# Will this change to a Trainium2 kernel pass its check?

The kernel runs 3 model parts in a row (bertl, mixerl, mpt1b) on the 8 cores of one Trainium2 chip. It is written with Tile and Bass and kept as a source tree under src/, which a build step joins into one file. The check builds it, runs it in the instruction-level simulator with the race detector on, and compares the outputs with a reference. The source before the change passes.

## The change

~~~diff
--- a/src/common/exchange.py
+++ b/src/common/exchange.py
@@ -10,20 +10,27 @@
     def __exit__(self, *exc):
         assert exc[0] or self.n == len(self.cc.sems), (self.name, self.n)
         return self.guard.__exit__(*exc)
-    def take(self):
+    def group(self, n):
         self.n += 1
-        return self.cc.sems[self.n - 1]
-    def _send(self, out, in_, hold, **word):
-        sem = self.take()
-        inc = self.cc.remote_dma_broadcast_einops(out, in_, remote_sem=sem, **word)
-        if hold is not None:
-            self.cc.wait_inc(sem, inc, acquire=[out], block_collective=hold)
-        return sem, inc, out
-    def landed(self, send):
-        sem, inc, out = send
-        self.cc.wait_inc(sem, inc, acquire=[out], block_collective=True)
-    def scatter(self, out, in_, pattern, hold=False, **sizes):
-        return self._send(out, in_, hold, rearrange=pattern, sizes=sizes or None)
-    def gather(self, out, in_, pattern, hold=False, **sizes):
-        return self._send(out, in_, hold, repeat=pattern, sizes=sizes or None)
+        return Group(self.cc.sems[self.n - 1], n)
+    def _send(self, out, in_, hold, group, **word):
+        group = group or self.group(1)
+        inc = self.cc.remote_dma_broadcast_einops(out, in_, remote_sem=group.sem, **word)
+        if group.add(inc, [out]) and hold is not None:
+            self.cc.wait_inc(group.sem, group.total, acquire=group.outs, block_collective=hold)
+        return group
+    def landed(self, group):
+        self.cc.wait_inc(group.sem, group.total, acquire=group.outs, block_collective=True)
+    def scatter(self, out, in_, pattern, hold=False, group=None, **sizes):
+        return self._send(out, in_, hold, group, rearrange=pattern, sizes=sizes or None)
+    def gather(self, out, in_, pattern, hold=False, group=None, **sizes):
+        return self._send(out, in_, hold, group, repeat=pattern, sizes=sizes or None)
+class Group:
+    def __init__(self, sem, n):
+        self.sem, self.left, self.total, self.outs = sem, n, 0, []
+    def add(self, inc, outs):
+        self.left -= 1
+        self.total += inc
+        self.outs += outs
+        return self.left == 0
 
--- a/src/common/home.py
+++ b/src/common/home.py
@@ -2,17 +2,18 @@
 from concourse.replica_groups import get_cc_xor_peer_info
 from src.common.layout import CORES
 ARMS = 128
-def send(k, link, dst, src, own=()):
-    sem, total = link.take(), 0
+def send(k, link, dst, src, own=(), group=None):
+    group, other = group or link.group(1), range(1, CORES)
     for arm in k.tc.SwitchCoreId([mybir.EngineType.Pool], n=ARMS):
-        rank = arm.logical % CORES
-        if rank:
-            peer = get_cc_xor_peer_info(arm.logical, rank)
-            link.cc.remote_dma(dst(rank), src, remote_sem=sem, pid=peer.peer_pid, routing_id=peer.peer_routing_id, dma_engine_mask=peer.peer_dma_mask)
+        peer = {r: get_cc_xor_peer_info(arm.logical, r) for r in other}
+        if rank := arm.logical % CORES:
+            to = peer[rank]
+            link.cc.remote_dma(dst(rank), src, remote_sem=group.sem, pid=to.peer_pid, routing_id=to.peer_routing_id, dma_engine_mask=to.peer_dma_mask)
         else:
-            total = sum(bin(get_cc_xor_peer_info(arm.logical, r).peer_dma_mask).count("1") for r in range(1, CORES))
-            link.cc.wait_inc(sem, total, acquire=[dst(r) for r in range(1, CORES)])
+            inc, outs = sum(bin(p.peer_dma_mask).count("1") for p in peer.values()), [dst(r) for r in other]
+            if group.left == 1:
+                link.cc.wait_inc(group.sem, group.total + inc, acquire=group.outs + outs)
             for out, in_ in own:
                 k.nc.gpsimd.dma_start(out=out, in_=in_)
-    return total
+    group.add(inc, outs)
 
--- a/src/common/output.py
+++ b/src/common/output.py
@@ -11,9 +11,9 @@
         k.nc.sync.dma_start(out=k.outs[i][rows_, :], in_=k.every[i][rows_, :])
 def _y2(k, g, cols):
     return (t[128 * g : 128 * g + 128, cols].rearrange("(j r q) c -> j r q c", r=8, q=8) for t in (k.every[2], k.outs[2]))
-def send_piece(k, link, g, n, mine):
+def send_piece(k, link, g, n, mine, group):
     dst, out = _y2(k, g, slice(512 * n, 512 * n + 512))
-    home.send(k, link, lambda r: dst[:, r], mine[:], own=[(out[j, 0], mine[8 * j : 8 * j + 8, :]) for j in range(2)])
+    home.send(k, link, lambda r: dst[:, r], mine[:], own=[(out[j, 0], mine[8 * j : 8 * j + 8, :]) for j in range(2)], group=group)
 def store_pieces(k, g, cols, split):
     src, out = _y2(k, g, cols)
     with k.tc.If((k.pid_both if split else k.pid) == 0):
--- a/src/schedule.py
+++ b/src/schedule.py
@@ -48,8 +48,8 @@
 def down(k, w, hid, j, part):
     k.stream.drip()
     mlp.down(k, k.a[w], k.a[hid], j, k.a[part])
-def send_part(k, link, dst, src):
-    link.scatter(k.a[dst][:], k.a[src][:], "R (S q) n -> S (R q) n", S=8)
+def send_part(k, link, dst, src, group=None):
+    link.scatter(k.a[dst][:], k.a[src][:], "R (S q) n -> S (R q) n", group=group, S=8)
 def first_link(k):
     a = k.a
     with Link(k, "attention", 4, [a[n][:] for n in ("recvA", "recvB", "allxA0", "allxA1")]) as link:
@@ -74,7 +74,7 @@
 def second_link(k):
     a = k.a
     outs = [a[n][:] for n in ("allxB", *(f"rp{j}" for j in range(6)), "ht", "ot")]
-    with Link(k, "tokens", 11, [*outs, k.every[0][0:768, :]]) as link:
+    with Link(k, "tokens", 8, [*outs, k.every[0][0:768, :]]) as link:
         mpt1b_loads.up(k)
         for j in range(6):
             for m in range(2 * j, 2 * j + 2) if j < 2 else ():
@@ -82,20 +82,22 @@
             if j == 0:
                 outproj.flip_b(k)
                 link.gather(a["allxB"][:], a["x1TB"][:], "R p k t -> S p R k t")
+                early = link.group(4)
                 consts.columns(k, "vecs1", "cols1", 6)
                 consts.selectors(k)
                 residual.keep(k, "B")
             down(k, "wd", f"hidA{j // 3}", j % 3, f"part{j}")
-            send_part(k, link, f"rp{j}", f"part{j}")
+            send_part(k, link, f"rp{j}", f"part{j}", early if j < 4 else None)
         for m in range(2):
             up(k, "wu", "allxB", "hidB", m, "bertl")
         secondnorm.add_kept(k, "A")
         for tiles in ([0, 1, 2, 3], [4], [5]):
             secondnorm.add_up(k, "A", tiles)
         secondnorm.second_norm(k, "A")
+        tokennorm.norm(k)
+        sent = link.scatter(a["ht"][:], a["h"][:], "R (j q) (S c) -> S (R q) j c", hold=None, S=8, q=16)
         rows_out(k, link, 0, 0, 3, a["y0A"][0:48])
-        tokennorm.norm(k)
-        link.scatter(a["ht"][:], a["h"][:], "R (j q) (S c) -> S (R q) j c", hold=True, S=8, q=16)
+        link.landed(sent)
         rows_out(k, link, 0, 3, 6, a["y0A"][48:96])
         for m in range(2, 4):
             up(k, "wu", "allxB", "hidB", m, "bertl")
@@ -109,7 +111,7 @@
 def third_link(k):
     a = k.a
     outs = ("alln0", "alln1", *(f"mrp{j}" for j in range(6)), *(f"rp{j}" for j in range(6, 10)), "palln")
-    with Link(k, "channels", 15, [*(a[n][:] for n in outs), k.every[0][768:1280, :], k.every[1][0:512, :]]) as link:
+    with Link(k, "channels", 9, [*(a[n][:] for n in outs), k.every[0][768:1280, :], k.every[1][0:512, :]]) as link:
         for j in (8, 9):
             down(k, "wd", "hidB", j - 6, f"part{j}")
         channelnorm.norm(k)
@@ -119,9 +121,11 @@
             link.gather(a[f"alln{c}"][:], a[f"n1T{c}"][:], "R p k t -> S p R k t", hold=True)
         channelnorm.keep(k)
         warm(k, 20, 0)
+        behind = link.group(4)
         for j in range(6, 10):
-            send_part(k, link, f"rp{j}", f"part{j}")
+            send_part(k, link, f"rp{j}", f"part{j}", behind)
         mpt1b_loads.down(k)
+        early = link.group(3)
         folds, copies = iter(range(16)), iter(range(6))
         def unit(name, n_folds):
             if isinstance(name, tuple):
@@ -129,7 +133,7 @@
             else:
                 down(k, "cwd", f"mhid{name // 4}", name % 4, f"mpart{name}")
                 if name < 4:
-                    send_part(k, link, f"mrp{name}", f"mpart{name}")
+                    send_part(k, link, f"mrp{name}", f"mpart{name}", early if name < 3 else None)
             for j in islice(copies, 1):
                 copy_out(k, 0, j)
             for _ in range(n_folds):
@@ -144,13 +148,15 @@
         secondnorm.add_kept(k, "B")
         secondnorm.add_up(k, "B", [6, 7, 8, 9])
         finish.finish(k, 0, lambda made: norm.norm(k, made))
-        rows_out(k, link, 1, 0, 4, a["y1"][0:64])
         unit(4, 0)
         unit(5, 0)
         norm.flip(k)
-        link.gather(a["palln"][:], a["pnT"][:], "R p k t -> S p R k t", hold=True)
+        sent = link.gather(a["palln"][:], a["pnT"][:], "R p k t -> S p R k t", hold=None)
+        rows_out(k, link, 1, 0, 4, a["y1"][0:64])
+        link.landed(sent)
+        last = link.group(2)
         for j in (4, 5):
-            send_part(k, link, f"mrp{j}", f"mpart{j}")
+            send_part(k, link, f"mrp{j}", f"mpart{j}", last)
         mpt1b_finish.odd_rows(k)
         secondnorm.second_norm(k, "B")
         rows_out(k, link, 0, 6, 10, a["y0B"][:])
@@ -158,7 +164,7 @@
 def fourth_link(k):
     a = k.a
     copies = iter([*((1, j) for j in range(4)), *((0, j) for j in range(6, 10)), (1, 4), (1, 5)])
-    with Link(k, "mpt", 17, [a[f"prp{i}"][:] for i in range(8)] + [k.every[1][512:768, :], k.every[2][:, :]]) as link:
+    with Link(k, "mpt", 13, [a[f"prp{i}"][:] for i in range(8)] + [k.every[1][512:768, :], k.every[2][:, :]]) as link:
         for m in range(8):
             k.stream.drip()
             mlp.up(k, a[f"pwu{m // 4}"], a["palln"], a["phid"], m, None, 0, wm=m % 4)
@@ -166,19 +172,20 @@
             if m == 3:
                 finish.finish(k, 1)
                 rows_out(k, link, 1, 4, 6, a["y1"][64:96])
+        stored = [link.group(3), link.group(3), link.group(1), link.group(1)]
         for i, (g, n) in enumerate(mpt1b.PIECES):
             if i in (1, 2):
                 copy_out(k, *next(copies))
             mlp.down(k, a[f"pwd{n}"], a["phid"], g, a[f"ppart{i}"])
             link.scatter(a[f"prp{i}"][:], a[f"ppart{i}"][:], "R (S x) n -> S (R x) n", S=8)
             if i >= mpt1b.LAG:
-                finish_piece(k, link, i - mpt1b.LAG)
+                finish_piece(k, link, i - mpt1b.LAG, stored)
         for i in range(len(mpt1b.PIECES) - mpt1b.LAG, len(mpt1b.PIECES)):
-            finish_piece(k, link, i)
-def finish_piece(k, link, i):
+            finish_piece(k, link, i, stored)
+def finish_piece(k, link, i, stored):
     g, n = mpt1b.PIECES[i]
     mpt1b_finish.finish(k, i)
-    send_piece(k, link, g, n, k.a[f"y2_{i}"])
+    send_piece(k, link, g, n, k.a[f"y2_{i}"], stored[g + (2 if n == 3 else 0)])
     if n >= 2:
         store_pieces(k, g, slice(0, 1536) if n == 2 else slice(1536, 2048), split=(g, n) != (0, 2))
 
~~~

## Review

The change groups several sends on one semaphore and moves waits. This opens lines 1 to 80 of the schedule: in which order do the sends, waits and readers of the received tiles stand, and do the counts passed to Link match?

~~~text
$ cat -n src/schedule.py | sed -n '1,80p'
1	from itertools import islice
2	from concourse.mybir import EngineType
3	from src.bertl import config as bertl
4	from src.bertl import loads as bertl_loads
5	from src.bertl import outproj, residual, secondnorm
6	from src.bertl import plan as bertl_plan
7	from src.bertl.attention import group_a, group_b
8	from src.common import consts, mlp, plan, rows, stream
9	from src.common.arena import Arena, plan_of
10	from src.common.ctx import BF, Ctx
11	from src.common.exchange import Link
12	from src.common.output import copy_out, rows_out, send_piece, store_pieces
13	from src.common.section import Sems
14	from src.common.warm import warm
15	from src.mixerl import channelnorm, finish, tokenmix, tokennorm
16	from src.mixerl import config as mixerl
17	from src.mixerl import loads as mixerl_loads
18	from src.mixerl import plan as mixerl_plan
19	from src.mpt1b import config as mpt1b
20	from src.mpt1b import finish as mpt1b_finish
21	from src.mpt1b import fold, norm
22	from src.mpt1b import loads as mpt1b_loads
23	from src.mpt1b import plan as mpt1b_plan
24	def run(tc, ins, outs):
25	    k = Ctx(tc, ins, outs)
26	    k.a = Arena(tc.nc, plan_of([plan.PLAN, bertl_plan.PLAN, mixerl_plan.PLAN, mpt1b_plan.PLAN]))
27	    k.sems, k.stream = Sems(tc), stream.Stream(k)
28	    k.every = [tc.nc.dram_tensor(f"every{i}", list(o.shape), BF) for i, o in enumerate(outs)]
29	    with tc.manual_schedule():
30	        tc.nc.scalar.preload_act_table_set("natural_log_exp_and_others")
31	        bertl_loads.head(k)
32	        rows.table(k)
33	        consts.matrices(k)
34	        bertl_loads.value_bias(k)
35	        consts.other_heads(k)
36	        bertl_loads.own_rows(k)
37	        bertl_loads.rest(k)
38	        bertl_loads.vectors(k, "vecs1", mixerl.VECS)
39	        mixerl_loads.weights(k)
40	        first_link(k)
41	        second_link(k)
42	        third_link(k)
43	        fourth_link(k)
44	def up(k, w, x, hid, m, layer):
45	    k.stream.drip()
46	    cols, col = ("cols0", bertl.COL["b_up"]) if layer == "bertl" else ("cols1", mixerl.COL["b_c0up"])
47	    mlp.up(k, k.a[w], k.a[x], k.a[hid], m, k.a[cols], col)
48	def down(k, w, hid, j, part):
49	    k.stream.drip()
50	    mlp.down(k, k.a[w], k.a[hid], j, k.a[part])
51	def send_part(k, link, dst, src):
52	    link.scatter(k.a[dst][:], k.a[src][:], "R (S q) n -> S (R q) n", S=8)
53	def first_link(k):
54	    a = k.a
55	    with Link(k, "attention", 4, [a[n][:] for n in ("recvA", "recvB", "allxA0", "allxA1")]) as link:
56	        group_a(k)
57	        k.pid = k.nc.sync.partition_id()
58	        k.pid_both = k.nc.partition_id([EngineType.SP, EngineType.Activation])
59	        link.scatter(a["recvA"][:], a["mixA"][:], "R p S t -> S p R t")
60	        warm(k, 8, 3)
61	        outproj.project_a(k)
62	        group_b(k, lambda k: outproj.flip(k, "A"))
63	        first = link.gather(a["allxA0"][:], a["x1TA"][:, 0], "R p k t -> S p R k t", hold=None)
64	        link.scatter(a["recvB"][:], a["mixB"][:], "R p S t -> S p R t")
65	        k.nc.scalar.preload_act_table_set("gelu_apprx_tanh_and_others")
66	        residual.keep(k, "A")
67	        warm(k, 12, 0)
68	        link.landed(first)
69	        link.gather(a["allxA1"][:], a["x1TA"][:, 1], "R p k t -> S p R k t", hold=True)
70	        for m in range(3):
71	            up(k, "wu", "allxA0", "hidA0", m, "bertl")
72	        outproj.project_b(k)
73	        up(k, "wu", "allxA0", "hidA0", 3, "bertl")
74	def second_link(k):
75	    a = k.a
76	    outs = [a[n][:] for n in ("allxB", *(f"rp{j}" for j in range(6)), "ht", "ot")]
77	    with Link(k, "tokens", 11, [*outs, k.every[0][0:768, :]]) as link:
78	        mpt1b_loads.up(k)
79	        for j in range(6):
80	            for m in range(2 * j, 2 * j + 2) if j < 2 else ():
~~~

The rest of the second link and the third and fourth links lie after line 80 of the schedule: which readers of the received tiles follow which sends there?

~~~text
$ cat -n src/schedule.py | sed -n '81,160p'
81	                up(k, "wu", "allxA1", "hidA1", m, "bertl")
82	            if j == 0:
83	                outproj.flip_b(k)
84	                link.gather(a["allxB"][:], a["x1TB"][:], "R p k t -> S p R k t")
85	                consts.columns(k, "vecs1", "cols1", 6)
86	                consts.selectors(k)
87	                residual.keep(k, "B")
88	            down(k, "wd", f"hidA{j // 3}", j % 3, f"part{j}")
89	            send_part(k, link, f"rp{j}", f"part{j}")
90	        for m in range(2):
91	            up(k, "wu", "allxB", "hidB", m, "bertl")
92	        secondnorm.add_kept(k, "A")
93	        for tiles in ([0, 1, 2, 3], [4], [5]):
94	            secondnorm.add_up(k, "A", tiles)
95	        secondnorm.second_norm(k, "A")
96	        rows_out(k, link, 0, 0, 3, a["y0A"][0:48])
97	        tokennorm.norm(k)
98	        link.scatter(a["ht"][:], a["h"][:], "R (j q) (S c) -> S (R q) j c", hold=True, S=8, q=16)
99	        rows_out(k, link, 0, 3, 6, a["y0A"][48:96])
100	        for m in range(2, 4):
101	            up(k, "wu", "allxB", "hidB", m, "bertl")
102	        warm(k, 4, 0)
103	        for j in (6, 7):
104	            down(k, "wd", "hidB", j - 6, f"part{j}")
105	        warm(k, 12, 0)
106	        tokenmix.up(k)
107	        tokenmix.down(k)
108	        link.scatter(a["ot"][:], a["o2"][:], "R (S q) j c -> S (j q) (R c)", hold=True, S=8, q=16)
109	def third_link(k):
110	    a = k.a
111	    outs = ("alln0", "alln1", *(f"mrp{j}" for j in range(6)), *(f"rp{j}" for j in range(6, 10)), "palln")
112	    with Link(k, "channels", 15, [*(a[n][:] for n in outs), k.every[0][768:1280, :], k.every[1][0:512, :]]) as link:
113	        for j in (8, 9):
114	            down(k, "wd", "hidB", j - 6, f"part{j}")
115	        channelnorm.norm(k)
116	        warm(k, 10, 0)
117	        channelnorm.flip(k)
118	        for c in range(2):
119	            link.gather(a[f"alln{c}"][:], a[f"n1T{c}"][:], "R p k t -> S p R k t", hold=True)
120	        channelnorm.keep(k)
121	        warm(k, 20, 0)
122	        for j in range(6, 10):
123	            send_part(k, link, f"rp{j}", f"part{j}")
124	        mpt1b_loads.down(k)
125	        folds, copies = iter(range(16)), iter(range(6))
126	        def unit(name, n_folds):
127	            if isinstance(name, tuple):
128	                up(k, "cwu", f"alln{name[0]}", f"mhid{name[0]}", name[1], "mixerl")
129	            else:
130	                down(k, "cwd", f"mhid{name // 4}", name % 4, f"mpart{name}")
131	                if name < 4:
132	                    send_part(k, link, f"mrp{name}", f"mpart{name}")
133	            for j in islice(copies, 1):
134	                copy_out(k, 0, j)
135	            for _ in range(n_folds):
136	                fold.fold(k, next(folds))
137	        for m in range(4):
138	            unit((0, m), 2)
139	        unit((1, 0), 1)
140	        for j in range(4):
141	            unit(j, 1)
142	        for m in range(1, 4):
143	            unit((1, m), 1)
144	        secondnorm.add_kept(k, "B")
145	        secondnorm.add_up(k, "B", [6, 7, 8, 9])
146	        finish.finish(k, 0, lambda made: norm.norm(k, made))
147	        rows_out(k, link, 1, 0, 4, a["y1"][0:64])
148	        unit(4, 0)
149	        unit(5, 0)
150	        norm.flip(k)
151	        link.gather(a["palln"][:], a["pnT"][:], "R p k t -> S p R k t", hold=True)
152	        for j in (4, 5):
153	            send_part(k, link, f"mrp{j}", f"mpart{j}")
154	        mpt1b_finish.odd_rows(k)
155	        secondnorm.second_norm(k, "B")
156	        rows_out(k, link, 0, 6, 10, a["y0B"][:])
157	        warm(k, 8, 0)
158	def fourth_link(k):
159	    a = k.a
160	    copies = iter([*((1, j) for j in range(4)), *((0, j) for j in range(6, 10)), (1, 4), (1, 5)])
~~~

The lines showed the receivers of rp tiles, such as secondnorm.add_up at lines 93 to 94, after the sends. This opens the tail of the schedule: in which order are the pieces sent and stored?

~~~text
$ cat -n src/schedule.py | sed -n '158,200p'
158	def fourth_link(k):
159	    a = k.a
160	    copies = iter([*((1, j) for j in range(4)), *((0, j) for j in range(6, 10)), (1, 4), (1, 5)])
161	    with Link(k, "mpt", 17, [a[f"prp{i}"][:] for i in range(8)] + [k.every[1][512:768, :], k.every[2][:, :]]) as link:
162	        for m in range(8):
163	            k.stream.drip()
164	            mlp.up(k, a[f"pwu{m // 4}"], a["palln"], a["phid"], m, None, 0, wm=m % 4)
165	            copy_out(k, *next(copies))
166	            if m == 3:
167	                finish.finish(k, 1)
168	                rows_out(k, link, 1, 4, 6, a["y1"][64:96])
169	        for i, (g, n) in enumerate(mpt1b.PIECES):
170	            if i in (1, 2):
171	                copy_out(k, *next(copies))
172	            mlp.down(k, a[f"pwd{n}"], a["phid"], g, a[f"ppart{i}"])
173	            link.scatter(a[f"prp{i}"][:], a[f"ppart{i}"][:], "R (S x) n -> S (R x) n", S=8)
174	            if i >= mpt1b.LAG:
175	                finish_piece(k, link, i - mpt1b.LAG)
176	        for i in range(len(mpt1b.PIECES) - mpt1b.LAG, len(mpt1b.PIECES)):
177	            finish_piece(k, link, i)
178	def finish_piece(k, link, i):
179	    g, n = mpt1b.PIECES[i]
180	    mpt1b_finish.finish(k, i)
181	    send_piece(k, link, g, n, k.a[f"y2_{i}"])
182	    if n >= 2:
183	        store_pieces(k, g, slice(0, 1536) if n == 2 else slice(1536, 2048), split=(g, n) != (0, 2))
~~~

The schedule names rows_out, copy_out, send_piece and store_pieces. This opens the output file: which reads of the every tensors follow which waits, and on which engine?

~~~text
$ cat -n src/common/output.py | sed -n '1,40p'
1	from src.common import home
2	def rows_out(k, link, i, first, last, src):
3	    dst, out = (t[128 * first : 128 * last, :].rearrange("(j r q) c -> j r q c", r=8, q=16) for t in (k.every[i], k.outs[i]))
4	    home.send(k, link, lambda r: dst[:, r], src)
5	    with k.tc.If(k.pid == 0):
6	        for j in range(last - first):
7	            k.nc.sync.dma_start(out=out[j, 0], in_=src[16 * j : 16 * j + 16, :])
8	def copy_out(k, i, j):
9	    rows_ = slice(128 * j + 16, 128 * j + 128)
10	    with k.tc.If(k.pid == 0):
11	        k.nc.sync.dma_start(out=k.outs[i][rows_, :], in_=k.every[i][rows_, :])
12	def _y2(k, g, cols):
13	    return (t[128 * g : 128 * g + 128, cols].rearrange("(j r q) c -> j r q c", r=8, q=8) for t in (k.every[2], k.outs[2]))
14	def send_piece(k, link, g, n, mine):
15	    dst, out = _y2(k, g, slice(512 * n, 512 * n + 512))
16	    home.send(k, link, lambda r: dst[:, r], mine[:], own=[(out[j, 0], mine[8 * j : 8 * j + 8, :]) for j in range(2)])
17	def store_pieces(k, g, cols, split):
18	    src, out = _y2(k, g, cols)
19	    with k.tc.If((k.pid_both if split else k.pid) == 0):
20	        for j in range(2):
21	            (k.nc.scalar if split and j else k.nc.sync).dma_start(out=out[j, 1:], in_=src[j, 1:])
~~~

The tail of the schedule depends on the constants PIECES and LAG of the mpt1b configuration. This looks for both names over src: in which order do the pieces run, and which piece is last of each group?

~~~text
$ grep -rnE 'PIECES|LAG\b|link\.|\.take\(|home\.|_y2|wait_inc' src
src/mpt1b/config.py:2:LAG = 3
src/mpt1b/config.py:3:PIECES = [(g, n) for g in range(2) for n in range(3)] + [(0, 3), (1, 3)]
src/mpt1b/finish.py:3:from src.mpt1b.config import PIECES
src/mpt1b/finish.py:19:    g, n = PIECES[i]
src/bertl/probs.py:3:LAG = 2
src/bertl/probs.py:54:    for i in range(len(steps) + LAG):
src/bertl/probs.py:58:        if i >= LAG:
src/bertl/probs.py:59:            c, r = steps[i - LAG]
src/bertl/probs.py:60:            add(k, c, r, *made[i - LAG])
src/bertl/probs.py:62:                due[min(i + 1, len(steps) + LAG - 1)] = c
src/schedule.py:52:    link.scatter(k.a[dst][:], k.a[src][:], "R (S q) n -> S (R q) n", S=8)
src/schedule.py:59:        link.scatter(a["recvA"][:], a["mixA"][:], "R p S t -> S p R t")
src/schedule.py:63:        first = link.gather(a["allxA0"][:], a["x1TA"][:, 0], "R p k t -> S p R k t", hold=None)
src/schedule.py:64:        link.scatter(a["recvB"][:], a["mixB"][:], "R p S t -> S p R t")
src/schedule.py:68:        link.landed(first)
src/schedule.py:69:        link.gather(a["allxA1"][:], a["x1TA"][:, 1], "R p k t -> S p R k t", hold=True)
src/schedule.py:84:                link.gather(a["allxB"][:], a["x1TB"][:], "R p k t -> S p R k t")
src/schedule.py:98:        link.scatter(a["ht"][:], a["h"][:], "R (j q) (S c) -> S (R q) j c", hold=True, S=8, q=16)
src/schedule.py:108:        link.scatter(a["ot"][:], a["o2"][:], "R (S q) j c -> S (j q) (R c)", hold=True, S=8, q=16)
src/schedule.py:119:            link.gather(a[f"alln{c}"][:], a[f"n1T{c}"][:], "R p k t -> S p R k t", hold=True)
src/schedule.py:151:        link.gather(a["palln"][:], a["pnT"][:], "R p k t -> S p R k t", hold=True)
src/schedule.py:169:        for i, (g, n) in enumerate(mpt1b.PIECES):
src/schedule.py:173:            link.scatter(a[f"prp{i}"][:], a[f"ppart{i}"][:], "R (S x) n -> S (R x) n", S=8)
src/schedule.py:174:            if i >= mpt1b.LAG:
src/schedule.py:175:                finish_piece(k, link, i - mpt1b.LAG)
src/schedule.py:176:        for i in range(len(mpt1b.PIECES) - mpt1b.LAG, len(mpt1b.PIECES)):
src/schedule.py:179:    g, n = mpt1b.PIECES[i]
src/common/section.py:29:        nc, sems = self.k.nc, self.k.sems.take()
src/common/output.py:4:    home.send(k, link, lambda r: dst[:, r], src)
src/common/output.py:12:def _y2(k, g, cols):
src/common/output.py:15:    dst, out = _y2(k, g, slice(512 * n, 512 * n + 512))
src/common/output.py:16:    home.send(k, link, lambda r: dst[:, r], mine[:], own=[(out[j, 0], mine[8 * j : 8 * j + 8, :]) for j in range(2)])
src/common/output.py:18:    src, out = _y2(k, g, cols)
src/common/home.py:6:    sem, total = link.take(), 0
src/common/home.py:11:            link.cc.remote_dma(dst(rank), src, remote_sem=sem, pid=peer.peer_pid, routing_id=peer.peer_routing_id, dma_engine_mask=peer.peer_dma_mask)
src/common/home.py:14:            link.cc.wait_inc(sem, total, acquire=[dst(r) for r in range(1, CORES)])
src/common/exchange.py:17:        sem = self.take()
src/common/exchange.py:20:            self.cc.wait_inc(sem, inc, acquire=[out], block_collective=hold)
src/common/exchange.py:24:        self.cc.wait_inc(sem, inc, acquire=[out], block_collective=True)
~~~

PIECES puts (0,2) third, (1,2) sixth and the n equal to 3 pieces last, so a store follows the last member of its group. The exchange and home files call remote_dma_broadcast_einops, wait_inc and remote_dma on the collective object of the library. This looks for the definitions in lib: where are these methods and the block_collective argument handled?

~~~text
$ grep -rnE 'block_collective|def wait_inc|def remote_dma|def collective|shared_outs' lib/concourse
(library or docs, not printed)
~~~

The grep pointed to wait_inc at lines 727 to 806 of lib/concourse/tile.py. This reads the lines before and into it: what does a wait without block_collective execute, and what does it acquire?

~~~text
$ cat -n lib/concourse/tile.py | sed -n '675,754p'
(library or docs, not printed)
~~~

wait_inc continues past its signature: what does a wait with block_collective execute?

~~~text
$ cat -n lib/concourse/tile.py | sed -n '755,834p'
(library or docs, not printed)
~~~

The lines of lib/concourse/tile.py showed that wait_inc on one of a collective's own slots, without block_collective, executes nothing itself, that this core's later accesses of the buffers in acquire= wait for the arrivals, and that with block_collective=True it runs as a wait on Pool that holds back this collective's own later sends until the count is reached. The hazards are bytes of y0A or y1 reused by work now ahead of rows_out, a group read before its last send, arm-dependent totals, a blocked Pool order, and mixed arrivals on one count. Which lines place y0A, y1, h, pnT and mpart?

~~~text
$ grep -rnE 'y0A|y0B|"y1"|"h"|"pnT"|mpart|"ht"|palln|x1TB|"mrp|"rp|y2_' src
src/mpt1b/norm.py:6:    x, ln = a["y1"], a["ln6"]
src/mpt1b/norm.py:21:            dst = a["pnT"][:, 4 * half : 4 * half + 4, :]
src/mpt1b/norm.py:25:            s.makes(e, a["pnT"])
src/mpt1b/plan.py:4:    "palln": (127488, (128, 8, 8, 32), BF, 4, 5),
src/mpt1b/plan.py:9:    "pnT": (119296, (128, 8, 32), BF, 5, 5),
src/mpt1b/plan.py:18:    PLAN[f"y2_{_i}"] = (67584 + 1024 * _i, (16, 512), BF, 5, 5)
src/mpt1b/finish.py:12:                full = s.pe.mark(nc.tensor.matmul(bank, lhsT=odd, rhs=a["y1"][:64, c], start=True, stop=True))
src/mpt1b/finish.py:15:        s.ends(full, a["ident"], a["y1"])
src/mpt1b/finish.py:26:        e = s.dve.mark(nc.vector.tensor_tensor(out=a[f"y2_{i}"][:], in0=bank, in1=x, op=ALU.add))
src/mpt1b/finish.py:28:        s.makes(e, a[f"y2_{i}"])
src/bertl/secondnorm.py:21:                rhs = a[f"rp{j}"][:, n * 512 : (n + 1) * 512]
src/bertl/secondnorm.py:24:        s.ends(m, a.pairs[SUMS], a["sel" + g], *(a[f"rp{j}"] for j in js))
src/bertl/plan.py:12:    "y0B": (86016, (64, 1024), BF, 4, 5),
src/bertl/plan.py:41:    "x1TB": (202240, (128, 8, 64), BF, 2, 2),
src/bertl/plan.py:44:    "y0A": (209408, (96, 1024), BF, 2, 4),
src/bertl/plan.py:56:    PLAN[f"rp{_j}"] = (121344 + 2048 * _j, (128, 1024), BF, 1, 3)
src/bertl/plan.py:59:    PLAN[f"rp{6 + _j}"] = (100864 + 2048 * _j, (128, 1024), BF, 4, 4)
src/schedule.py:76:    outs = [a[n][:] for n in ("allxB", *(f"rp{j}" for j in range(6)), "ht", "ot")]
src/schedule.py:84:                link.gather(a["allxB"][:], a["x1TB"][:], "R p k t -> S p R k t")
src/schedule.py:89:            send_part(k, link, f"rp{j}", f"part{j}")
src/schedule.py:96:        rows_out(k, link, 0, 0, 3, a["y0A"][0:48])
src/schedule.py:98:        link.scatter(a["ht"][:], a["h"][:], "R (j q) (S c) -> S (R q) j c", hold=True, S=8, q=16)
src/schedule.py:99:        rows_out(k, link, 0, 3, 6, a["y0A"][48:96])
src/schedule.py:111:    outs = ("alln0", "alln1", *(f"mrp{j}" for j in range(6)), *(f"rp{j}" for j in range(6, 10)), "palln")
src/schedule.py:123:            send_part(k, link, f"rp{j}", f"part{j}")
src/schedule.py:130:                down(k, "cwd", f"mhid{name // 4}", name % 4, f"mpart{name}")
src/schedule.py:132:                    send_part(k, link, f"mrp{name}", f"mpart{name}")
src/schedule.py:147:        rows_out(k, link, 1, 0, 4, a["y1"][0:64])
src/schedule.py:151:        link.gather(a["palln"][:], a["pnT"][:], "R p k t -> S p R k t", hold=True)
src/schedule.py:153:            send_part(k, link, f"mrp{j}", f"mpart{j}")
src/schedule.py:156:        rows_out(k, link, 0, 6, 10, a["y0B"][:])
src/schedule.py:164:            mlp.up(k, a[f"pwu{m // 4}"], a["palln"], a["phid"], m, None, 0, wm=m % 4)
src/schedule.py:168:                rows_out(k, link, 1, 4, 6, a["y1"][64:96])
src/schedule.py:181:    send_piece(k, link, g, n, k.a[f"y2_{i}"])
src/mixerl/tokenmix.py:10:                mm = nc.tensor.matmul(bank, lhsT=a["wtu"][:, j, m * 128 : (m + 1) * 128], rhs=a["ht"][:, j, :], start=j == 0, stop=j == TILES - 1)
src/mixerl/tokenmix.py:14:        s.ends(full, a["wtu"], a["ht"])
src/mixerl/channelnorm.py:11:        for x, last in (("y0A", False), ("ot", True)):
src/mixerl/channelnorm.py:23:        s.ends(full[3], a["ot"], a["y0A"], a["ident"])
src/mixerl/plan.py:10:    "ht": (4544, (128, 6, 128), BF, 1, 3),
src/mixerl/plan.py:13:    "h": (187904, (96, 1024), BF, 3, 3),
(50 lines in all)
~~~

The grep showed palln at 127488 and pnT at 119296 in src/mpt1b/plan.py; y0A lies at 209408 in phases 2 to 4 and h at 187904 in phase 3. This opens the mixerl plan: where do y1, mrp, mpart and the token and channel tiles lie and in which phases?

~~~text
$ cat -n src/mixerl/plan.py | sed -n '1,60p'
1	from src.common.ctx import BF, F32
2	PLAN = {
3	    "wtu": (6144, (128, 6, 512), BF, 0, 3),
4	    "wtd": (12288, (128, 4, 768), BF, 0, 3),
5	    "cwu": (18432, (128, 8, 512), BF, 0, 4),
6	    "cwd": (26624, (128, 4, 1024), BF, 0, 4),
7	    "r_gt": (79872, (96, 1024), BF, 0, 4),
8	    "r_bt": (81920, (96, 1024), BF, 0, 4),
9	    "r_bcd": (83968, (96, 1024), BF, 0, 4),
10	    "ht": (4544, (128, 6, 128), BF, 1, 3),
11	    "ot": (194048, (96, 1024), BF, 1, 3),
12	    "x1m": (183808, (96, 1024), F32, 3, 4),
13	    "h": (187904, (96, 1024), BF, 3, 3),
14	    "h1": (189952, (128, 4, 128), BF, 3, 3),
15	    "o2": (190976, (128, 6, 128), BF, 3, 3),
16	    "n1": (196096, (96, 1024), BF, 3, 3),
17	    "n1T0": (206848, (128, 8, 64), BF, 3, 4),
18	    "n1T1": (207872, (128, 8, 32), BF, 3, 4),
19	    "alln0": (88576, (128, 8, 8, 64), BF, 3, 4),
20	    "alln1": (96768, (128, 8, 8, 32), BF, 3, 4),
21	    "mhid0": (109056, (128, 4, 4, 128), BF, 4, 4),
22	    "mhid1": (113152, (128, 4, 2, 128), BF, 4, 4),
23	    "y1": (204800, (96, 1024), BF, 4, 5),
24	}
25	for _j, _at in enumerate((67584, 69632, 71680, 77824, 133632, 135680)):
26	    PLAN[f"mpart{_j}"] = (115200 + 2048 * _j, (128, 1024), BF, 4, 4)
27	    PLAN[f"mrp{_j}"] = (_at, (128, 1024), BF, 4, 4)
~~~

The plans showed y0A from 209408, y1 from 204800 and h at 187904, while pnT at 119296 lies over mpart2. The grep showed no printed line in which mrp tiles are read by name, and schedule lines 146 and 167 call finish for both halves. This opens src/mixerl/finish.py: which mrp tiles does each half read, and when is y1 written?

~~~text
$ cat -n src/mixerl/finish.py | sed -n '1,60p'
1	from src.common.ctx import ALU
2	from src.common.section import Section
3	PARTS = ((range(0, 4), slice(0, 64), 2), (range(4, 6), slice(64, 96), 2))
4	def _add_up(k, part):
5	    nc, a, s = k.nc, k.a, k.s
6	    tiles, rows, pair = PARTS[part]
7	    marks = []
8	    for n in range(2):
9	        for j in tiles:
10	            bank, rhs = a.pairs[pair][rows, n, :], a[f"mrp{j}"][:, n * 512 : (n + 1) * 512]
11	            mm = nc.tensor.matmul(bank, lhsT=a["selA"][:, j, rows], rhs=rhs, start=j == tiles[0], stop=j == tiles[-1])
12	        marks.append(s.pe.mark(mm))
13	    s.ends(marks[1], a["selA"], *(a[f"mrp{j}"] for j in tiles))
14	    return marks
15	def finish(k, part, then=None):
16	    nc, a = k.nc, k.a
17	    _, rows, pair = PARTS[part]
18	    with Section(k, f"finish_m{part}") as s:
19	        made, marks = _add_up(k, part), []
20	        for n in range(2):
21	            c = slice(n * 512, (n + 1) * 512)
22	            s.dve.wait(made[n])
23	            m = s.dve.mark(nc.vector.tensor_tensor(out=a["y1"][rows, c], in0=a.pairs[pair][rows, n, :], in1=a["x1m"][rows, c], op=ALU.add))
24	            marks.append(m)
25	        s.makes(m, a["y1"])
26	        s.ends(m, a["x1m"], a.pairs[pair])
27	        if then:
28	            then(marks)
~~~

Finish reads mrp0 to mrp3 for half 0 and mrp4 to mrp5 for half 1. The change moves tokennorm.norm and the ht scatter ahead of the first rows_out of y0A. This opens src/mixerl/tokennorm.py: which tiles and engines does it use, and does any write reach y0A?

~~~text
$ cat -n src/mixerl/tokennorm.py | sed -n '1,60p'
1	from src.common import norms
2	from src.common.section import Section
3	from src.mixerl.config import EPS
4	def norm(k):
5	    a = k.a
6	    x, ln = a["y0A"], a["ln4"]
7	    with Section(k, "token_norm") as s:
8	        marks = [norms.half_stats(k, ln, n, x[:, n * 512 : (n + 1) * 512]) for n in range(2)]
9	        mean, r, m, p = norms.moments(k, ln, 96, EPS, *marks)
10	        m = norms.affine(k, s.dve, a["h"][:], a["t"][:96], x[:], mean, r, a["r_gt"][:], a["r_bt"][:], m, p)
11	        s.makes(m, a["h"])
12	        s.ends(m, x, ln, a["t"], a["r_gt"], a["r_bt"])
~~~

Tokennorm reads y0A and writes h and t, so y0A survives. The equal sum of mask bits over arms was not shown. Does the changed kernel pass the check?

## Verdict

1. Several sends share slots with one wait for the summed count, and the ht and palln sends now precede the rows_out that stood before them, which comes between each send and its wait. Before, exchange.py gave each send its own slot and wait.
2. Early reads, the weightiest risk: secondnorm.add_up at schedule.py 94 and 145 follows the last rp send of its group. finish.py 10 reads mrp0-3 after unit(3) and mrp4-5 in the fourth link. Closed.
3. Counts: each grouped wait needs the full sum, so no subset meets it. Slots: tokens 1+1+2+1+1+2 = 8; channels 2+1+1+1+1+2+1 = 9; mpt 1+8+4 = 13. Closed.
4. Stores: PIECES puts (0,2), (1,2), (0,3) and (1,3) last in their groups, so store_pieces follows each full wait. Closed.
5. Bytes: tokennorm.py 6-12 reads y0A at 209408 without writing it, and writes h at 187904. y1 spans 204800-206848; pnT at 119296, mpart4-5 at 123392-127488 and palln at 127488 miss it. Closed.
6. Pool order: ht and palln are sent before rows_out, whose rank 0 wait executes nothing, and both landed waits follow; mrp4-5 still follow palln. No cycle was found.
7. Open: group.total takes the last rank 0 arm's mask sum, where the old home.py took each arm's own.

Forecast: passes.

## The check

~~~text
tile_stack_bertl_mixerl_mpt1b.py: 41 modules, 1412 lines
Relative error of output 0 in the simulator: 3.098e-03
Relative error of output 1 in the simulator: 4.519e-03
Relative error of output 2 in the simulator: 5.275e-03
1 passed
~~~

## What the pass rests on

The changed kernel passed, with relative errors from 3.098e-03 to 5.275e-03, so the open mask sum did no harm on these 8 cores. The summed count seems to carry the most. This looks in lib/concourse: how is SemaphoreRace related to RaceCondition?

~~~text
$ grep -rnE 'SemaphoreRace|class RaceCondition' lib/concourse
(library or docs, not printed)
~~~

This prints the count lines in src/common: where is the total summed and where is it read?

~~~text
$ grep -rnE 'total|\.left' src/common
src/common/home.py:14:            if group.left == 1:
src/common/home.py:15:                link.cc.wait_inc(group.sem, group.total + inc, acquire=group.outs + outs)
src/common/exchange.py:20:            self.cc.wait_inc(group.sem, group.total, acquire=group.outs, block_collective=hold)
src/common/exchange.py:23:        self.cc.wait_inc(group.sem, group.total, acquire=group.outs, block_collective=True)
src/common/exchange.py:30:        self.sem, self.left, self.total, self.outs = sem, n, 0, []
src/common/exchange.py:32:        self.left -= 1
src/common/exchange.py:33:        self.total += inc
src/common/exchange.py:35:        return self.left == 0
~~~

The lines showed that SemaphoreRace is a subclass of RaceCondition without saying when each is raised, and that line 33 of exchange.py sums the counts that lines 20 and 23 and home.py line 15 read. Does the check fail once a group's total keeps the last increment instead of the sum?

Line 33 of src/common/exchange.py sums the increments of all sends of a group, so the one wait is met after every arrival. With the last increment kept in its place, the early group of rp0 to rp3 waits for a quarter of its arrivals, and arrivals of any of these four parts can meet that count. secondnorm.add_up may then read rp tiles that peers have not filled, and the detector should see a wait that different increments can meet.

~~~diff
--- a/src/common/exchange.py
+++ b/src/common/exchange.py
@@ -30,7 +30,7 @@
         self.sem, self.left, self.total, self.outs = sem, n, 0, []
     def add(self, inc, outs):
         self.left -= 1
-        self.total += inc
+        self.total = inc
         self.outs += outs
         return self.left == 0
 
~~~

The build should pass and the run likely stops with a SemaphoreRace on the slot of the early group in the tokens link, at the wait for rp0 to rp3 on several workers.

~~~text
tile_stack_bertl_mixerl_mpt1b.py: 41 modules, 1412 lines
E   concourse.bass_interp.WorkerRaceCondition: Worker process crashed during simulation: 1 (exit code 1), 2 (exit code 1), 3 (exit code 1), 4 (exit code 1), 5 (exit code 1), 6 (exit code 1), 7 (exit code 1), 8 (exit code 1)
E   Worker 1 raised bass_rust.SemaphoreRace: PE (I-13124) waits for semaphore $134 collective_5_88 >= 16, which can be met by core 5 (I-1475) (incremented it to 2), core 3 (I-1475) (incremented it to 4), core 5 (I-1540) (incremented it to 6), core 3 (I-1540) (incremented it to 8), core 5 (I-1565) (incremented it to 10), core 3 (I-1565) (incremented it to 12), core 5 (I-1590) (incremented it to 14), core 3 (I-1590) (incremented it to 16) and also by core 1 (I-1540) (incremented it to 38), core 6 (I-1540) (incremented it to 40), core 1 (I-1565) (incremented it to 42), core 6 (I-1565) (incremented it to 44), core 1 (I-1590) (incremented it to 46), core 6 (I-1590) (incremented it to 48), core 7 (I-1475) (incremented it to 50), core 7 (I-1540) (incremented it to 52): on hardware the wait may pass after either.
E   (The other workers' errors are in this exception's `raised`, and on stderr.)
1 failed
~~~

## Why

In src/common/exchange.py, Group.add sums the increments of a group's sends, and the one wait that _send declares for the group asks for that sum, so no subset of its arrivals meets it. In src/schedule.py, secondnorm.add_up reads rp0 to rp3 after the wait of their group. The changed kernel passed. With line 33 keeping only the last increment, all eight workers crashed; worker 1 raised SemaphoreRace, where PE waited for collective_5_88 >= 16 and different increments, listed up to 52, could meet it. The message names no tile, and that run does not isolate the ht and palln sends issued before rows_out, or the grouped stores.

In these runs the kernel held where each slot's wait asked for the increments of every send on it, one or several, and failed where grouped waits asked for less.

Read before the verdict: src/schedule.py:1-80, src/schedule.py:81-160, src/schedule.py:158-200, src/common/output.py:1-40, lib/concourse/tile.py:675-754, lib/concourse/tile.py:755-834, src/mixerl/plan.py:1-60, src/mixerl/finish.py:1-60, src/mixerl/tokennorm.py:1-60.
